# Will this change to a Trainium2 kernel pass its check?

The kernel runs 3 model parts in a row (pe, gru, lumina) on the 8 cores of one Trainium2 chip. It is written with Tile and Bass and kept as a source tree under src/, which a build step joins into one file. The check builds it, runs it in the instruction-level simulator with the race detector on, and compares the outputs with a reference. The source before the change passes.

## The change

~~~diff
--- a/src/pe/attention.py
+++ b/src/pe/attention.py
@@ -26,23 +26,31 @@
         turned = L.turn(row[64:65, P * i : P * i + P], f.low[:, u % 2, i : i + 1], after=[f.joined[u], *f.free[5]], mark=i == tiles - 1)
     f.row[u] = L.act("copy", out=f.kit.pe.q[h][64:65, at : at + n], in_=row[64:65, :n], after=[turned])
     f.free[5] = [f.row[u]]
-def scores(f, u, pair):
+def score(f, u, pair, i):
     L, pe = f.L, f.kit.pe
     c, h, at, n, tiles = unit(u)
-    slot, bank, free = f.scores.take()
-    for i in range(2):
-        key = P * (2 * pair + i)
-        mark = L.pe("matmul", bank[:, i, :n], lhsT=pe.k[h][:, key : key + P], rhs=pe.q[h][:, at : at + n], start=True, stop=True, after=[f.row[u], *free], mark=i == 1)
-    out = f.pT[:, u % 2, 2 * pair : 2 * pair + 2, :n]
-    f.exp[u] = L.act("activation", out=out, in_=bank[:, :, :n], func=ACTF.Exp, scale=SCALE, after=[mark, *f.mixed.get(u - 2, [])])
-    f.scores.give(slot, f.exp[u])
-def mix(f, u, i):
+    if i == 0:
+        f.slot = f.scores.take()
+    slot, bank, free = f.slot
+    key = P * (2 * pair + i)
+    mark = L.pe("matmul", bank[:, i, :n], lhsT=pe.k[h][:, key : key + P], rhs=pe.q[h][:, at : at + n], start=True, stop=True, after=[f.row[u], *free], mark=i == 1)
+    if i:
+        out = f.pT[:, u % 2, 2 * pair : 2 * pair + 2, :n]
+        f.exp[u] = L.act("activation", out=out, in_=bank[:, :, :n], func=ACTF.Exp, scale=SCALE, after=[mark, *f.mixed.get(u - 2, [])])
+        f.scores.give(slot, f.exp[u])
+def mix(f, u, i, part):
     c, h, at, n, tiles = unit(u)
+    if i >= tiles:
+        return
     done = f.mixed.setdefault(u, [])
-    if i >= tiles or len(done) > i:
-        return
-    pairs = [(f.pT[:, u % 2, t, P * i : P * i + P], f.kit.pe.v65[:, t, h, :]) for t in range(TILES)]
-    done.append(f.L.group(f.psum[:, 4, 65 * i : 65 * i + 65], pairs, after=[f.exp[u], f.ready[2, 2], *f.free[4]]))
+    half = TILES // 2
+    for t in range(half * part, half * part + half):
+        last = t == TILES - 1
+        lhsT, rhs = f.pT[:, u % 2, t, P * i : P * i + P], f.kit.pe.v65[:, t, h, :]
+        flags = dict(start=t == 0, stop=last, after=[f.exp[u], f.ready[2, 2], *f.free[4]], mark=last)
+        mark = f.L.pe("matmul", f.psum[:, 4, 65 * i : 65 * i + 65], lhsT=lhsT, rhs=rhs, **flags)
+    if part:
+        done.append(mark)
 def divide(f, u):
     L = f.L
     c, h, at, n, tiles = unit(u)
--- a/src/pe/front.py
+++ b/src/pe/front.py
@@ -43,11 +43,11 @@
     with f.L.section():
         f.L.act("preload_act_table_set", "natural_log_exp_and_others", mark=False)
         qkv.fill_rows(f)
+        qkv.fold_norm(f)
         norm.rows(f, (0, 1))
         norm.turn(f, 0)
         norm.turn(f, 1)
         norm.rows(f, (2, 3))
-        qkv.fold_norm(f)
         qkv.trig_tables(f)
         todo = _maxima(f)
         _project(f, 0, turn=(2, 3, 4, 5), stats=(4, 5))
@@ -66,16 +66,17 @@
         for _ in range(n if todo else 0):
             next(todo)
     at, n = CHUNKS[c]
-    for i in range(2):
+    order = (1, 0) if c == len(CHUNKS) - 1 else (0, 1)
+    for i in order:
         qkv.project(f, i, c)
         if (i, c) == (0, 0):
             qkv.join_bias(f)
         qkv.store_raw(f, i, c)
         between()
-    for i in range(2):
+    for j, i in enumerate(order):
         qkv.rotate(f, i, c)
         for t in range(n // P // 2):
-            qkv.values(f, c, n // P // 2 * i + t)
+            qkv.values(f, c, n // P // 2 * j + t)
             between(1 if n == 512 else 2)
     qkv.store_values(f, c)
     while turn:
@@ -94,6 +95,9 @@
             yield attention.scores_max(f, u, i, j)
         attention.join_max(f, u)
         late = u
+        if not u:
+            yield attention.place_max(f, late)
+            late = None
     yield attention.place_max(f, late)
     while True:
         yield None
@@ -104,21 +108,28 @@
         while u not in f.row:
             next(todo)
         for pair in range(TILES // 2):
-            attention.scores(f, u, pair)
-            for _ in range(AHEAD[u][pair]):
-                next(todo)
             if pair == 1 and u > 1 and u % HEADS:
                 attention.store(f, u - 2)
             if u in MOD_UNITS and pair == 0:
                 f.mod.piece(f.modbank, 3, f.free[4])
-            if u and pair >= 1:
-                attention.mix(f, u - 1, pair - 1)
+            steps = [lambda i=i: attention.score(f, u, pair, i) for i in range(2)]
+            if u and pair:
+                steps += [lambda i=i: attention.mix(f, u - 1, pair - 1, i) for i in range(2)]
+            _between(steps, todo, AHEAD[u][pair])
         if u:
             attention.divide(f, u - 1)
         if u == MOD_UNITS[-1]:
             f.free[4] = [f.mod.finish(f.modbank)]
     for i in range(attention.unit(last)[4]):
-        attention.mix(f, last, i)
+        attention.mix(f, last, i, 0)
+        attention.mix(f, last, i, 1)
     attention.divide(f, last)
     attention.store(f, last)
+def _between(steps, todo, n):
+    done = 0
+    for i, step in enumerate(steps):
+        step()
+        while done < n * (i + 1) // len(steps):
+            next(todo)
+            done += 1
 
--- a/src/pe/load.py
+++ b/src/pe/load.py
@@ -18,8 +18,7 @@
     pe.wqkv = [kit.arena.tile("pe_wqkv", [P, KD, 128], BF, i, 3) for i in range(3)]
     return [whole(tile, src) for tile, src in zip(pe.wqkv, srcs)]
 def first_weights(kit):
-    x = tokens(kit)
-    return x[:2] + head_weights(kit) + x[2:]
+    return head_weights(kit) + tokens(kit)
 def tokens(kit):
     rows = kit.ins["pe_x"][:, :].rearrange("(t p) f -> p t f", p=P)
     kit.pe.x = [kit.arena.tile("pe_x", [P, D], BF, t, TILES) for t in range(TILES)]
~~~

## Review

The change splits score and mix steps, moves fold_norm, the projection order, place_max and the load order. What does src/pe/attention.py hold before the change?

~~~text
$ cat -n src/pe/attention.py | sed -n '1,80p'
1	from src.common.names import ACTF, ALU, AX, P
2	from src.pe.config import CHUNKS, HEADS, SCALE, SPAN, TILES
3	UNITS = [(c, h) for c in (1, 2, 0) for h in range(HEADS)]
4	def unit(u):
5	    c, h = UNITS[u]
6	    at, n = CHUNKS[c]
7	    return c, h, at, n, n // P
8	def scores_max(f, u, i, j):
9	    L, pe = f.L, f.kit.pe
10	    c, h, at, n, tiles = unit(u)
11	    key, width = CHUNKS[j]
12	    slot, bank, free = f.smax.take()
13	    q = pe.q[h][:, at + P * i : at + P * i + P]
14	    mark = L.pe("matmul", bank[:, :width], lhsT=q, rhs=pe.k[h][:, key : key + width], start=True, stop=True, after=[f.ready[0, c], f.ready[1, j], f.filled, *free], mark=True)
15	    f.reduced[u] = L.dve("tensor_reduce", out=f.small[:, u % 2, i, j : j + 1], in_=bank[:, :width], axis=AX.X, op=ALU.max, after=[mark])
16	    f.smax.give(slot, f.reduced[u])
17	def join_max(f, u):
18	    tiles = unit(u)[4]
19	    out, parts = f.low[:, u % 2, :tiles], f.small[:, u % 2, :tiles, 0:3]
20	    f.joined[u] = f.L.dve("tensor_reduce", out=out, in_=parts, axis=AX.X, op=ALU.max, negate=True, after=[f.reduced[u]])
21	def place_max(f, u):
22	    L = f.L
23	    c, h, at, n, tiles = unit(u)
24	    row = f.bf16(5)
25	    for i in range(tiles):
26	        turned = L.turn(row[64:65, P * i : P * i + P], f.low[:, u % 2, i : i + 1], after=[f.joined[u], *f.free[5]], mark=i == tiles - 1)
27	    f.row[u] = L.act("copy", out=f.kit.pe.q[h][64:65, at : at + n], in_=row[64:65, :n], after=[turned])
28	    f.free[5] = [f.row[u]]
29	def scores(f, u, pair):
30	    L, pe = f.L, f.kit.pe
31	    c, h, at, n, tiles = unit(u)
32	    slot, bank, free = f.scores.take()
33	    for i in range(2):
34	        key = P * (2 * pair + i)
35	        mark = L.pe("matmul", bank[:, i, :n], lhsT=pe.k[h][:, key : key + P], rhs=pe.q[h][:, at : at + n], start=True, stop=True, after=[f.row[u], *free], mark=i == 1)
36	    out = f.pT[:, u % 2, 2 * pair : 2 * pair + 2, :n]
37	    f.exp[u] = L.act("activation", out=out, in_=bank[:, :, :n], func=ACTF.Exp, scale=SCALE, after=[mark, *f.mixed.get(u - 2, [])])
38	    f.scores.give(slot, f.exp[u])
39	def mix(f, u, i):
40	    c, h, at, n, tiles = unit(u)
41	    done = f.mixed.setdefault(u, [])
42	    if i >= tiles or len(done) > i:
43	        return
44	    pairs = [(f.pT[:, u % 2, t, P * i : P * i + P], f.kit.pe.v65[:, t, h, :]) for t in range(TILES)]
45	    done.append(f.L.group(f.psum[:, 4, 65 * i : 65 * i + 65], pairs, after=[f.exp[u], f.ready[2, 2], *f.free[4]]))
46	def divide(f, u):
47	    L = f.L
48	    c, h, at, n, tiles = unit(u)
49	    bank = f.psum[:, 4, : 65 * tiles].rearrange("p (t e) -> p t e", e=65)
50	    inverse = f.inverse[:, u % 2, :tiles]
51	    mark = L.dve("reciprocal", inverse, bank[:, :, 64], after=f.mixed[u])
52	    shape = [P, tiles, 64]
53	    out = f.mixn[:, c % 2, :tiles, 64 * h : 64 * h + 64]
54	    f.divided[u] = L.dve("tensor_tensor", out=out, in0=bank[:, :, 0:64], in1=inverse[:, :, None].to_broadcast(shape), op=ALU.mult, after=[mark])
55	    f.free[4] = [f.divided[u]]
56	def store(f, u):
57	    L = f.L
58	    c, h, at, n, tiles = unit(u)
59	    first = at // P
60	    bank = f.bf16(5)
61	    for i in range(tiles):
62	        mark = L.turn(bank[:, P * i : P * i + P], f.mixn[:, c % 2, i, :], after=[f.divided[u - 1], f.divided[u], *f.free[5]], mark=i == tiles - 1)
63	    src = bank[:, :n].rearrange("p (t s j) -> p s t j", s=8, j=SPAN)
64	    out = f.kit.pe.mixT[:, :, first : first + tiles, :]
65	    f.free[5] = [L.act("activation", out=out, in_=src, func=ACTF.Identity, bias=f.bias[:, 2:3], after=[mark])]
~~~

The lines show scores and mix as whole groups before the change, with bank 4 for mixes and bank 5 for turned maxima and store. Which yields, pools and orders does src/pe/front.py set around them?

~~~text
$ cat -n src/pe/front.py | sed -n '1,80p'
1	from src.common.lanes import Lanes, Ring
2	from src.common.names import BF, F32, P
3	from src.lumina.modulate import Modulation
4	from src.pe import attention, norm, qkv
5	from src.pe.config import CHUNKS, D, HEADS, KD, SPAN, T, TILES
6	UNITS = attention.UNITS
7	EARLY = 1
8	AHEAD = ((4, 3, 3, 3, 3), (3, 3, 3, 2, 2), (3, 3, 3, 2, 2), (2, 2, 1, 1, 1), (1, 1, 1, 1, 1), (0,) * 5)
9	MOD_UNITS = (1, 2, 3)
10	class Front:
11	    def __init__(self, kit):
12	        arena, pe = kit.arena, kit.pe
13	        self.kit, self.L = kit, Lanes(kit, "front")
14	        self.psum = arena.bank("pe_front", [P, 8, 512], F32)
15	        self.work = arena.tile("pe_stats", [P, TILES, 16], F32)
16	        nrm = arena.tile("pe_nrm", [P, 4, D], BF)
17	        self.nrm = Ring([nrm[:, i] for i in range(4)])
18	        self.hT = arena.tile("pe_hT", [P, KD, T], BF)
19	        self.raw = arena.tile("pe_raw", [P, 2, T], BF)
20	        turned = arena.tile("pe_turned", [P, 2, 2, 512], BF)
21	        self.turned = Ring([turned[:, i] for i in range(2)])
22	        self.bias, self.gain = arena.tile("pe_bias", [P, 3], F32), arena.tile("pe_gain", [P, KD], F32)
23	        self.cos, self.sin = arena.tile("pe_cos", [P, T], BF), arena.tile("pe_sin", [P, T], BF)
24	        self.pT = arena.tile("pe_pT", [P, 2, TILES, 512], BF)
25	        self.mixn = arena.tile("pe_mixn", [P, 2, 4, P], BF)
26	        self.small = arena.tile("pe_small", [P, 2, 4, 4], F32)
27	        self.low = arena.tile("pe_low", [P, 2, 4], BF)
28	        self.inverse = arena.tile("pe_inv", [P, 2, 4], F32)
29	        pe.mixT = arena.tile("pe_mixT", [P, 8, TILES, SPAN], BF)
30	        self.turn = Ring([self.bf16(0), self.bf16(1)])
31	        self.smax = Ring([self.psum[:, 6], self.psum[:, 7]])
32	        self.free = {bank: [] for bank in range(8)}
33	        self.stats, self.evac = {}, {}
34	        self.mod = Modulation(kit, self.L)
35	        self.modbank = self.psum[:, 4, 300:309]
36	        self.projected, self.ready = {}, {}
37	        self.reduced, self.joined, self.row, self.exp, self.mixed, self.divided = {}, {}, {}, {}, {}, {}
38	    def bf16(self, bank):
39	        return self.psum[:, bank].bitcast(BF)
40	def run(kit):
41	    f = Front(kit)
42	    qkv.head_tiles(f)
43	    with f.L.section():
44	        f.L.act("preload_act_table_set", "natural_log_exp_and_others", mark=False)
45	        qkv.fill_rows(f)
46	        norm.rows(f, (0, 1))
47	        norm.turn(f, 0)
48	        norm.turn(f, 1)
49	        norm.rows(f, (2, 3))
50	        qkv.fold_norm(f)
51	        qkv.trig_tables(f)
52	        todo = _maxima(f)
53	        _project(f, 0, turn=(2, 3, 4, 5), stats=(4, 5))
54	        _project(f, 1, turn=(6, 7, 8, 9), stats=(6, 7, 8, 9))
55	        f.free[4] = [f.mod.silu_of_condition(f.bf16(4), f.free[4])]
56	        _project(f, 2, todo=todo)
57	        _attend(f, todo)
58	    return f.mod
59	def _project(f, c, turn=(), todo=None, stats=()):
60	    turn = list(turn)
61	    for t in stats[::2]:
62	        norm.rows(f, (t, t + 1))
63	    def between(n=2):
64	        if turn:
65	            norm.turn(f, turn.pop(0))
66	        for _ in range(n if todo else 0):
67	            next(todo)
68	    at, n = CHUNKS[c]
69	    for i in range(2):
70	        qkv.project(f, i, c)
71	        if (i, c) == (0, 0):
72	            qkv.join_bias(f)
73	        qkv.store_raw(f, i, c)
74	        between()
75	    for i in range(2):
76	        qkv.rotate(f, i, c)
77	        for t in range(n // P // 2):
78	            qkv.values(f, c, n // P // 2 * i + t)
79	            between(1 if n == 512 else 2)
80	    qkv.store_values(f, c)
~~~

The listing stops at line 80, and the file may run on. How do the maxima generator and the attention loop continue from line 80?

~~~text
$ cat -n src/pe/front.py | sed -n '81,140p'
81	    while turn:
82	        norm.turn(f, turn.pop(0))
83	def _maxima(f):
84	    for u in range(EARLY):
85	        for j in range(2):
86	            for i in range(4):
87	                yield attention.scores_max(f, u, i, j)
88	    late = None
89	    for u, (c, _) in enumerate(UNITS):
90	        for n, (i, j) in enumerate((i, j) for i in range(CHUNKS[c][1] // P) for j in range(2 if u < EARLY else 0, 3)):
91	            if n == 3 and late is not None:
92	                yield attention.place_max(f, late)
93	                late = None
94	            yield attention.scores_max(f, u, i, j)
95	        attention.join_max(f, u)
96	        late = u
97	    yield attention.place_max(f, late)
98	    while True:
99	        yield None
100	def _attend(f, todo):
101	    f.scores = Ring([f.psum[:, 0:2], f.psum[:, 2:4]], [f.turn.free[0] + f.turn.free[1], f.free[2] + f.free[3]])
102	    last = len(UNITS) - 1
103	    for u in range(last + 1):
104	        while u not in f.row:
105	            next(todo)
106	        for pair in range(TILES // 2):
107	            attention.scores(f, u, pair)
108	            for _ in range(AHEAD[u][pair]):
109	                next(todo)
110	            if pair == 1 and u > 1 and u % HEADS:
111	                attention.store(f, u - 2)
112	            if u in MOD_UNITS and pair == 0:
113	                f.mod.piece(f.modbank, 3, f.free[4])
114	            if u and pair >= 1:
115	                attention.mix(f, u - 1, pair - 1)
116	        if u:
117	            attention.divide(f, u - 1)
118	        if u == MOD_UNITS[-1]:
119	            f.free[4] = [f.mod.finish(f.modbank)]
120	    for i in range(attention.unit(last)[4]):
121	        attention.mix(f, last, i)
122	    attention.divide(f, last)
123	    attention.store(f, last)
~~~

Before the change place_max for unit 0 comes after three scores_max of unit 1; the diff moves it ahead of them. Bank 4 is shared by mixes and modbank, and the projection of chunk 2 carries maxima. The hazards are bank 5 reuse, bank 4 groups, swapped chunk 2, fold_norm order and load order. What banks and free lists does src/pe/qkv.py use?

~~~text
$ cat -n src/pe/qkv.py | sed -n '1,80p'
1	from src.common.names import ACTF, ALU, BF, P
2	from src.pe.config import CHUNKS, HEADS, KD, T, TILES
3	def head_tiles(f):
4	    L, pe, arena = f.L, f.kit.pe, f.kit.arena
5	    pe.q = [arena.tile("pe_q", [P, T], BF, h, HEADS) for h in range(HEADS)]
6	    pe.k = [arena.tile("pe_k", [P, T], BF, h, HEADS) for h in range(HEADS)]
7	    pe.v65 = arena.tile("pe_v65", [P, TILES, HEADS, 65], BF)
8	def fill_rows(f):
9	    L, pe = f.L, f.kit.pe
10	    for tile in (*pe.k, *pe.q):
11	        zeros = L.dve("memset", tile[64:P, :], 0.0)
12	    L.dve("memset", pe.v65[:, :, :, 64:65], 1.0)
13	    for tile in pe.k:
14	        f.filled = L.pool("memset", tile[64:65, :], 1.0, after=[zeros])
15	def fold_norm(f):
16	    L, pe = f.L, f.kit.pe
17	    bank = f.psum[:, 5]
18	    f.weights = []
19	    wide = L.dve("tensor_copy", out=f.gain[:], in_=pe.first[:, 0])
20	    for i, w in enumerate(pe.wqkv):
21	        mark = L.group(bank[:, i : i + 1], [(w[:, k, :], pe.first[:, 1, k : k + 1]) for k in range(KD)])
22	        if i < 2:
23	            gain = pe.first[:, 0, :, None].to_broadcast([P, KD, P])
24	            done = L.dve("tensor_tensor", out=w[:], in0=w[:], in1=gain, op=ALU.mult, after=[mark])
25	        else:
26	            for k in range(KD):
27	                done = L.act("activation", out=w[:, k, :], in_=w[:, k, :], func=ACTF.Copy, scale=f.gain[:, k : k + 1], after=[mark, wide])
28	        f.weights.append(done)
29	    f.free[5] = [mark]
30	def join_bias(f):
31	    L, cols = f.L, f.kit.pe.cols
32	    bank = f.bf16(4)
33	    turned = L.turn(bank[:, : cols.n], cols.rows[:], after=f.free[4], mark=True)
34	    mark = L.dve("tensor_copy", out=cols.cols[:], in_=bank[:, : cols.n], after=[turned])
35	    for i, name in enumerate(("b_q", "b_k", "b_v")):
36	        done = L.dve("tensor_tensor", out=f.bias[:, i : i + 1], in0=f.psum[:, 5, i : i + 1], in1=cols.col(name), op=ALU.add, after=[mark, *f.free[5]])
37	    f.free[4], f.free[5] = [mark], [done]
38	    f.biased = done
39	def wide_trig(kit):
40	    pe = kit.pe
41	    pe.wide = kit.arena.tile("pe_trig128", [P, 2, TILES, HEADS, 32, 2], BF)
42	    for i in range(2):
43	        for h in range(HEADS):
44	            for two in range(2):
45	                kit.nc.gpsimd.tensor_copy(out=pe.wide[:, i, :, h, :, two], in_=pe.trig[:, i])
46	def trig_tables(f):
47	    L, wide = f.L, f.kit.pe.wide
48	    for i, table in enumerate((f.cos, f.sin)):
49	        banks = f.psum[:, (6, 2)[i] : (6, 2)[i] + 2].rearrange("p b n -> p (b n)").bitcast(BF)
50	        for t in range(TILES):
51	            mark = L.turn(banks[:, P * t : P * t + P], wide[:, i, t].rearrange("p h i two -> p (h i two)"), mark=t == TILES - 1)
52	        src = banks[:, :T].rearrange("f (t p) -> f p t", p=P)
53	        f.trig = L.act("copy", out=table[:].rearrange("f (p t) -> f p t", t=TILES), in_=src, after=[mark])
54	        for bank in range(2):
55	            f.free[(6, 2)[i] + bank] = [f.trig]
56	    f.smax.free = [f.free[6], f.free[7]]
57	def project(f, i, c):
58	    at, n = CHUNKS[c]
59	    bank = f.psum[:, 2 + i]
60	    tiles = [f.evac[t] for t in range(at // P, (at + n) // P)]
61	    pairs = [(f.kit.pe.wqkv[i][:, k, :], f.hT[:, k, at : at + n]) for k in range(KD)]
62	    f.projected[i] = f.L.group(bank[:, :n], pairs, after=[*tiles, f.weights[i], *f.free[2 + i]])
63	def store_raw(f, i, c):
64	    at, n = CHUNKS[c]
65	    out, bias = f.raw[:, i, at : at + n], f.bias[:, i : i + 1]
66	    done = f.L.act("activation", out=out, in_=f.psum[:, 2 + i, :n], func=ACTF.Identity, bias=bias, after=[f.projected[i], f.biased])
67	    f.free[2 + i] = [done]
68	def rotate(f, i, c):
69	    L, pe = f.L, f.kit.pe
70	    at, n = CHUNKS[c]
71	    cols = slice(at, at + n)
72	    (raw,) = f.free[2 + i]
73	    slot, work, free = f.turned.take()
74	    straight, crossed = work[:, 0], work[:, 1]
75	    bank = f.psum[:, 4]
76	    mark = L.pe("matmul", bank[:, :n], lhsT=f.kit.const.turn[:], rhs=f.raw[:, i, cols], start=True, stop=True, after=[raw, *f.free[4]], mark=True)
77	    a = L.dve("tensor_tensor", out=straight[:, :n], in0=f.raw[:, i, cols], in1=f.cos[:, cols], op=ALU.mult, after=[raw, f.trig, *free])
78	    b = L.dve("tensor_tensor", out=crossed[:, :n], in0=bank[:, :n], in1=f.sin[:, cols], op=ALU.mult, after=[mark, f.trig, *free])
79	    f.free[4] = [b]
80	    for h, out in enumerate((pe.q, pe.k)[i]):
~~~

The previous part of src/pe/qkv.py covers its lines to 80, and whether more lines follow is unknown. Which functions stand from line 81 on?

~~~text
$ cat -n src/pe/qkv.py | sed -n '81,150p'
81	        rows = slice(64 * h, 64 * h + 64)
82	        done = L.dve("tensor_tensor", out=out[0:64, cols], in0=straight[rows, :n], in1=crossed[rows, :n], op=ALU.add, after=[a, b])
83	    f.turned.give(slot, done)
84	    f.ready[i, c] = done
85	def values(f, c, i):
86	    L = f.L
87	    t = CHUNKS[c][0] // P + i
88	    pairs = [(f.hT[:, k, P * t : P * t + P], f.kit.pe.wqkv[2][:, k, :]) for k in range(KD)]
89	    f.values = L.group(f.psum[:, 5, P * i : P * i + P], pairs, after=[f.evac[t], f.weights[2], *f.free[5]])
90	def store_values(f, c):
91	    at, n = CHUNKS[c]
92	    tiles = n // P
93	    src = f.psum[:, 5, :n].rearrange("p (t h e) -> p t h e", t=tiles, h=HEADS)
94	    done = f.L.act("copy", out=f.kit.pe.v65[:, at // P : at // P + tiles, :, 0:64], in_=src, after=[f.values])
95	    f.free[5] = [done]
96	    f.ready[2, c] = done
~~~

The split mix replaces L.group by plain matmuls, so the meaning of mark and after matters. How does src/common/lanes.py turn marks and waits into semaphores?

~~~text
$ cat -n src/common/lanes.py | sed -n '1,80p'
1	from contextlib import contextmanager
2	ENGINES = ("tensor", "vector", "scalar", "gpsimd", "sync")
3	class Lanes:
4	    def __init__(self, kit, name):
5	        self.kit, self.name = kit, name
6	        self.sems = {e: kit.tc.alloc_semaphore(f"{name}_{e}") for e in ENGINES[:4]}
7	        self.count = dict.fromkeys(ENGINES, 0)
8	        self.seen = {(a, b): 0 for a in ENGINES for b in ENGINES}
9	        self.last, self.unmarked = {}, {e: set() for e in ENGINES}
10	        self.extra = []
11	    @contextmanager
12	    def section(self):
13	        done = {}
14	        with self.kit.tc.tile_critical(name=self.name, done=done):
15	            yield self
16	            for tensor, marks in self.last.items():
17	                for engine, n in marks.items():
18	                    done.setdefault((self.sems[engine], n), []).append(self.kit.arena.placed[tensor][:])
19	            for key, tile in self.extra:
20	                done.setdefault(key, []).append(tile[:])
21	            assert not any(self.unmarked.values()), f"unmarked at the end: {self.unmarked}"
22	    def _waits(self, engine, after):
23	        need = {}
24	        for other, n in after:
25	            if n > self.seen[engine, other]:
26	                need[other] = max(n, need.get(other, 0))
27	        for other, n in need.items():
28	            self.seen[engine, other] = n
29	        return list(need.items())
30	    def _emit(self, engine, method, after, mark, operands, args, kwargs):
31	        waits = self._waits(engine, after)
32	        issuer = getattr(self.kit.nc, engine)
33	        attach = 0 if engine == "tensor" else 1
34	        for other, n in waits[attach:]:
35	            issuer.wait_ge(self.sems[other], n)
36	        ins = getattr(issuer, method)(*args, **kwargs)
37	        for other, n in waits[:attach]:
38	            ins.wait_op(self.sems[other], n, "sem-ge")
39	        names = self.unmarked[engine]
40	        names.update(ap.tensor.name for ap in (*args, *kwargs.values(), *operands) if hasattr(ap, "tensor"))
41	        if not mark:
42	            return None
43	        ins.then_inc(self.sems[engine], 1)
44	        self.count[engine] += 1
45	        for name in names:
46	            self.last.setdefault(name, {})[engine] = self.count[engine]
47	        names.clear()
48	        return (engine, self.count[engine])
49	    def pe(self, method, *args, after=(), mark=False, **kwargs):
50	        return self._emit("tensor", method, after, mark, (), args, kwargs)
51	    def dve(self, method, *args, after=(), mark=True, **kwargs):
52	        return self._emit("vector", method, after, mark, (), args, kwargs)
53	    def act(self, method, *args, after=(), mark=True, **kwargs):
54	        return self._emit("scalar", method, after, mark, (), args, kwargs)
55	    def pool(self, method, *args, after=(), mark=True, **kwargs):
56	        after = [*after, ("gpsimd", self.count["gpsimd"])]
57	        return self._emit("gpsimd", method, after, mark, (), args, kwargs)
58	    def sp(self, method, *args, after=(), **kwargs):
59	        for other, n in self._waits("sync", after):
60	            self.kit.nc.sync.wait_ge(self.sems[other], n)
61	        return getattr(self.kit.nc.sync, method)(*args, **kwargs)
62	    def group(self, out, pairs, after=(), **kwargs):
63	        pairs = list(pairs)
64	        for i, (lhsT, rhs) in enumerate(pairs):
65	            last = i == len(pairs) - 1
66	            mark = self.pe("matmul", out, lhsT=lhsT, rhs=rhs, start=i == 0, stop=last, after=after if i == 0 else (), mark=last, **kwargs)
67	        return mark
68	    def turn(self, out, in_, after=(), mark=False):
69	        rows, base = in_.shape[0], in_.base_partition()
70	        ident = self.kit.const.ident[base : base + rows, base : base + rows]
71	        return self.pe("transpose", out=out, in_=in_, identity=ident, after=after, mark=mark)
72	class Ring:
73	    def __init__(self, bufs, free=None):
74	        self.bufs = bufs
75	        self.free = free or [[] for _ in bufs]
76	        self.at = -1
77	    def take(self):
78	        self.at = (self.at + 1) % len(self.bufs)
79	        return self.at, self.bufs[self.at], self.free[self.at]
80	    def give(self, at, *marks):
~~~

The lines show explicit waits on banks 2 to 5 in qkv and per-engine counts in Lanes; the chunk 2 swap keeps keyed waits. The load list is reordered in the change, so the place of the tiles and DMA queues decides that hazard. What does src/pe/load.py hold around first_weights?

~~~text
$ cat -n src/pe/load.py | sed -n '1,60p'
1	from concourse import bass
2	from src.common.columns import Columns
3	from src.common.names import BF, P
4	from src.common.stream import whole
5	from src.pe.config import D, FF, HALF, KD, KF, SPAN, TILES, VECTORS
6	def first_loads(kit):
7	    nc, ins, pe, arena = kit.nc, kit.ins, kit.pe, kit.arena
8	    pe.trig = arena.tile("pe_trig", [P, 2, TILES, 32], BF)
9	    for i, name in enumerate(("pe_cos", "pe_sin")):
10	        nc.scalar.dma_start(out=pe.trig[:, i], in_=ins[name][:, :].rearrange("(p t) i -> p t i", p=P))
11	    pe.first = arena.tile("pe_first", [P, 2, KD], BF)
12	    for i, name in enumerate(("pe_g_a", "pe_b_a")):
13	        nc.scalar.dma_start(out=pe.first[:, i], in_=ins[name][:].rearrange("(p k) -> p k", k=KD))
14	    pe.cols = Columns(nc, arena, nc.scalar, "pe_rows", "pe_cols", [(v, ins[f"pe_{v}"]) for v in VECTORS])
15	def head_weights(kit):
16	    pe = kit.pe
17	    srcs = [kit.ins[f"pe_w_{w}"][:, :].rearrange("(p k) n -> p k n", k=KD) for w in "qkv"]
18	    pe.wqkv = [kit.arena.tile("pe_wqkv", [P, KD, 128], BF, i, 3) for i in range(3)]
19	    return [whole(tile, src) for tile, src in zip(pe.wqkv, srcs)]
20	def first_weights(kit):
21	    x = tokens(kit)
22	    return x[:2] + head_weights(kit) + x[2:]
23	def tokens(kit):
24	    rows = kit.ins["pe_x"][:, :].rearrange("(t p) f -> p t f", p=P)
25	    kit.pe.x = [kit.arena.tile("pe_x", [P, D], BF, t, TILES) for t in range(TILES)]
26	    return [whole(x, rows[:, t]) for t, x in enumerate(kit.pe.x)]
27	def own_rows(kit, pid):
28	    pe = kit.pe
29	    pe.xown = kit.arena.tile("pe_xown", [HALF, 2, D], BF)
30	    src = kit.ins["pe_x"][:, :].rearrange("(t s j) f -> s t j f", s=8, j=SPAN)
31	    parts = []
32	    for t in range(TILES):
33	        half, at = divmod(t * SPAN, HALF)
34	        parts.append((pe.xown[at : at + SPAN, half], src[bass.ds(pid, 1), t].rearrange("s j f -> (s j) f")))
35	    return [(pe.xown, parts)]
36	def early_weights(kit):
37	    pe = kit.pe
38	    pe.wo = kit.arena.tile("pe_wo", [P, KD, D], BF)
39	    pe.wup = []
40	    return [whole(pe.wo, kit.ins["pe_w_o"][:, :].rearrange("(k p) n -> p k n", p=P))] + up_weights(kit, "pe_wup", 0)
41	def up_weights(kit, buf, first):
42	    up = kit.ins["pe_w_up"][:, :].rearrange("(k p) n -> p k n", p=P)
43	    n = FF // 4
44	    tiles = [kit.arena.tile(buf, [P, KD, n], BF, i, 2) for i in range(2)]
45	    kit.pe.wup += tiles
46	    return [whole(t, up[:, :, n * i : n * i + n]) for i, t in enumerate(tiles, first)]
47	def late_weights(kit):
48	    ins, pe, arena = kit.ins, kit.pe, kit.arena
49	    down = ins["pe_w_down"][:, :].rearrange("(k p) n -> p k n", p=P)
50	    n = KF // 8
51	    pe.wdown = [arena.tile("pe_wdown", [P, n, D], BF, i, 8) for i in range(8)]
52	    out = [whole(t, down[:, n * i : n * i + n]) for i, t in enumerate(pe.wdown)]
53	    return out
~~~

The loads returned by first_weights pass through src/common/stream.py. How does that module assign loads to queues, pieces and semaphores?

~~~text
$ cat -n src/common/stream.py | sed -n '1,80p'
1	from src.common.names import nbytes
2	PIECE = 4096
3	class Stream:
4	    def __init__(self, kit, queue, depth):
5	        self.kit, self.queue, self.n = kit, queue, 0
6	        self.ring = [kit.tc.alloc_semaphore(f"stream{i}") for i in range(depth)]
7	    def load(self, items, queue=None, depth=None):
8	        ring = self.ring[:depth]
9	        for tile, parts in items:
10	            pieces = [piece for part in parts for piece in _pieces(*part)]
11	            for first in range(0, len(pieces), len(ring)):
12	                self._start(tile, pieces[first : first + len(ring)], queue or self.queue, ring)
13	    def _start(self, tile, pieces, queue, ring):
14	        sems = [ring[(self.n + i) % len(ring)] for i in range(len(pieces))]
15	        self.n += len(pieces)
16	        with self.kit.tc.tile_critical(name=f"load{self.n}", done={(sem, 16): [tile[:]] for sem in sems}):
17	            for sem, (out, src) in zip(sems, pieces):
18	                queue.dma_start(out=out, in_=src).then_inc(sem, 16)
19	    def load_in(self, L, items, after):
20	        n = 0
21	        for tile, parts in items:
22	            for part in parts:
23	                for out, src in _pieces(*part):
24	                    sem = self.ring[n]
25	                    n += 1
26	                    L.sp("dma_start", out=out, in_=src, after=after).then_inc(sem, 16)
27	                    L.extra.append(((sem, 16), tile))
28	def _pieces(out, src):
29	    if len(out.shape) < 3:
30	        return [(out, src)]
31	    _, k, n = out.shape
32	    row = n * nbytes(out.dtype)
33	    if k * row <= PIECE:
34	        return [(out, src)]
35	    step = max(1, PIECE // row)
36	    return [(out[:, i : min(i + step, k)], src[:, i : min(i + step, k)]) for i in range(0, k, step)]
37	def whole(tile, src):
38	    return tile, [(tile[:], src)]
~~~

Bank 4 columns 300 to 308 belong to the modulation while mixes use the same bank. What does src/lumina/modulate.py do in silu_of_condition, piece and finish?

~~~text
$ cat -n src/lumina/modulate.py | sed -n '1,70p'
1	from src.common.names import ACTF, ALU, BF, F32, P
2	from src.lumina.config import KD, MOD_TILES, MODS
3	class Modulation:
4	    def __init__(self, kit, L):
5	        arena = kit.arena
6	        self.kit, self.L, self.m = kit, L, 0
7	        self.work = arena.tile("lu_silu", [P, 3, KD], F32)
8	        self.silu = arena.tile("lu_silub", [P, KD], BF)
9	        self.own = arena.tile("lu_modown", [P, MOD_TILES], F32)
10	    def silu_of_condition(self, bank, after):
11	        L, cols = self.L, self.kit.lumina.cols
12	        turned = L.turn(bank[:, : cols.n], cols.rows[:], after=after, mark=True)
13	        read = L.dve("tensor_copy", out=cols.cols[:], in_=bank[:, : cols.n], after=[turned])
14	        cond = cols.cols_of("cond")
15	        a, b, s = (self.work[:, i, :] for i in range(3))
16	        low = L.dve("tensor_scalar_min", a, cond, 0.0, after=[read])
17	        high = L.dve("tensor_scalar_max", b, cond, 0.0)
18	        low = L.act("activation", out=a, in_=a, func=ACTF.Exp, after=[low])
19	        high = L.act("activation", out=b, in_=b, func=ACTF.Exp, scale=-1.0, after=[high])
20	        mark = L.dve("tensor_tensor", out=b, in0=a, in1=b, op=ALU.add, after=[low, high])
21	        mark = L.dve("reciprocal", b, b, after=[mark])
22	        mark = L.dve("tensor_tensor", out=s, in0=a, in1=b, op=ALU.mult, after=[mark])
23	        self.ready = L.dve("tensor_tensor", out=self.silu[:], in0=s, in1=cond, op=ALU.mult, after=[mark])
24	        return read
25	    def piece(self, bank, n, after):
26	        w = self.kit.lumina.wmod
27	        for m in range(self.m, self.m + n):
28	            pairs = [(w[:, k, P * m : P * m + P], self.silu[:, k : k + 1]) for k in range(KD)]
29	            self.mark = self.L.group(bank[:, m : m + 1], pairs, after=[self.ready, *after])
30	        self.m += n
31	    def finish(self, bank):
32	        assert self.m == MOD_TILES
33	        return self.L.dve("tensor_tensor", out=self.own[:], in0=bank, in1=self.kit.lumina.cols.cols_of("b_mod"), op=ALU.add, after=[self.mark])
34	    def gather(self):
35	        lu = self.kit.lumina
36	        lu.mods = self.kit.arena.tile("lu_mods", [P, 8, MOD_TILES], F32)
37	        self.kit.exchange.gather(lu.mods[:], self.own[:], "R p m -> S p R m")
38	def gains(L):
39	    lu = L.kit.lumina
40	    lu.more = L.kit.arena.tile("lu_more", [P, 2, KD], F32)
41	    return lambda: [L.dve("tensor_scalar_add", lu.more[:, i, :], mod(L.kit, m), 1.0) for i, m in enumerate((1, 4))]
42	def mod(kit, m):
43	    assert 0 <= m < MODS
44	    return kit.lumina.mods[:].rearrange("p r i -> p (r i)")[:, KD * m : KD * m + KD]
~~~

The counts of generator steps in chunk 2 depend on the chunk sizes. What values do CHUNKS, TILES and HEADS have in src/pe/config.py?

~~~text
$ cat -n src/pe/config.py | sed -n '1,30p'
1	from src.common.names import SHARD8
2	T, D, DH, FF = 1280, 1024, 64, 4096
3	EPS = 1e-5
4	HEADS = 2
5	TILES, KD, KF = T // 128, D // 128, FF // 128
6	SPAN = 16
7	OWN = TILES * SPAN
8	HALF = OWN // 2
9	FREE_TILES = 4
10	CHUNKS = ((0, 256), (256, 512), (768, 512))
11	SCALE = 0.125
12	SHARDS = {
13	    "pe_w_q": (None, SHARD8),
14	    "pe_w_k": (None, SHARD8),
15	    "pe_w_v": (None, SHARD8),
16	    "pe_b_q": (SHARD8,),
17	    "pe_b_k": (SHARD8,),
18	    "pe_b_v": (SHARD8,),
19	}
20	VECTORS = ("b_q", "b_k", "b_v", "b_o", "ls_a", "g_m", "b_m", "b_up", "b_down", "ls_m")
~~~

Stream gives each piece of a load a ring semaphore with done value 16, and CHUNKS are 256, 512, 512, so chunk 2 takes 8 generator steps (4 plus 4). The split mix leaves a bank 4 accumulation open while other matmuls run. Which pages in docs/ say what start=True does to neighbouring PSUM bytes and whether groups may interleave?

~~~text
$ grep -rnE 'start=True|interleav.*(matmul|group|accum)|accumulation group|pending.zero|zero region' docs
(library or docs, not printed)
~~~

Generator steps write banks 5, 6, 7, never bank 4 in the read lines. The grep had pointed to docs/trainium-docs/memories/02-psum.md, lines 124 to 173, on zero regions and the group check. What does the group check refuse?

~~~text
$ cat -n docs/trainium-docs/memories/02-psum.md | sed -n '124,175p'
(library or docs, not printed)
~~~

Line 169 of 02-psum.md says that the simulator's group check, for matmuls without skip_group_check=True, allows one open group per bank and quadrant. The open question for the run: does the changed kernel keep every group, wait and generator step in order?

## Verdict

1. The change splits score and mix around generator steps, places unit 0's maxima sooner, swaps q and k in chunk 2, and moves fold_norm and its loads forward.
2. Main risk, bank 4: a mix group now stays open while next(todo) runs. By AHEAD, a step falls inside an open group at pairs 1 and 2 of units 1 and 2, and there it is a scores_max into bank 6 or 7 (front.py 31); the place_max steps into bank 5 (attention.py 24) fall elsewhere. mod.piece runs at pair 0 and the mixes at pairs 1 to 4, those of the last unit after the loop, each closed before the next. free[4] makes a new group wait for rotate's product at first, later for divide or finish.
3. Bank 5: chunk 2 takes 4 + 4 = 8 steps, which are the 2 x 4 early maxima. place_max(0) comes 5 steps later, after store_values, and waits for free[5].
4. Row 64 of q[0] is written after turned, which follows unit 0's scores_max on the tensor engine. low is rewritten after reduced[u], behind the earlier turn.
5. exp waits for mixed[u-2], whose marks come with the last matmul; PE order covers the unmarked ones. Both score matmuls carry the slot's waits.
6. Chunk 2 swap: banks 2 + i, ready[i, c] and free[4] are keyed or chained; join_bias stays in chunk 0.
7. fold_norm: weights, mark and wide are explicit waits; it uses bank 5, norm.turn banks 0 and 1.
8. Loads: 13 single pieces as before, so later semaphores keep their places.
9. Waits point to earlier emitted work, so no cycle is seen.

Forecast: passes.

## The check

~~~text
tile_stack_pe_gru_lumina.py: 45 modules, 1821 lines
Relative error of output 0 in the simulator: 2.964e-03
Relative error of output 1 in the simulator: 3.948e-03
Relative error of output 2 in the simulator: 4.400e-03
1 passed
~~~

## What the pass rests on

The run passed with relative errors up to 4.400e-03, so the groups, waits and steps kept their order in this run. This trial takes the free[4] wait from the split mix matmuls. Does anything else still order the mixes of a unit behind the divide that reads bank 4?

The list free[4] makes each mix matmul into bank 4 wait until the last listed reader has read that bank: rotate for unit 0, later divide of the previous unit or finish of the modulation. Without it, mix of unit 3, issued in unit 4 from pair 1 on, has ahead of it no mod.piece and no store that would wait for the vector engine. The divide of unit 2 can then still read columns 0 to 259 while the tensor engine overwrites them, so the race detector should report a RaceCondition on pe_front.

~~~diff
--- a/src/pe/attention.py
+++ b/src/pe/attention.py
@@ -47,7 +47,7 @@
     for t in range(half * part, half * part + half):
         last = t == TILES - 1
         lhsT, rhs = f.pT[:, u % 2, t, P * i : P * i + P], f.kit.pe.v65[:, t, h, :]
-        flags = dict(start=t == 0, stop=last, after=[f.exp[u], f.ready[2, 2], *f.free[4]], mark=last)
+        flags = dict(start=t == 0, stop=last, after=[f.exp[u], f.ready[2, 2]], mark=last)
         mark = f.L.pe("matmul", f.psum[:, 4, 65 * i : 65 * i + 65], lhsT=lhsT, rhs=rhs, **flags)
     if part:
         done.append(mark)
~~~

The build should succeed and the simulator should stop with a RaceCondition in bank 4 of pe_front, between a mix matmul of unit 3 on the tensor engine and the vector engine's divide of unit 2.

~~~text
tile_stack_pe_gru_lumina.py: 45 modules, 1821 lines
E   concourse.bass_interp.WorkerRaceCondition: Worker process crashed during simulation: 1 (exit code 1), 2 (exit code 1), 3 (exit code 1), 4 (exit code 1), 5 (exit code 1), 6 (exit code 1), 7 (exit code 1), 8 (exit code 1)
E   Worker 1 raised bass_rust.PsumBankConflict: PSUM bank conflict (core 0): PE WRITE(pe_front_0_271) and the earlier DVE READ(pe_front_0_271) both use PSUM bank 4, partitions 0-31, and nothing orders them: the earlier instruction is DVE instruction #157 and engine PE is only synchronized with DVE instructions through #153. Two engines may not access one 2048-byte PSUM bank within the same 32-partition quadrant at the same time, reads included and whether or not their bytes overlap (here partitions 0-127 on DVE and 0-127 on PE): the bank is one single-ported RAM per partition and the hardware does not arbitrate. On trn2 the NEFF runs to completion and NRT reports TRAINIUM_NC_ERROR_TYPE_PSUM_COLLISION (NRT_EXEC_COMPLETED_WITH_ERR, code 1004), a colliding read can return corrupted data and a colliding Activation or DVE write is mostly dropped; measured for every pairing of a PE write, an Activation read or write and a DVE read or write in one block, clean across quadrants and across banks. Order the two with a semaphore wait, or put them on different banks. (neuron-cc's scheduler fence
E   Prior Instruction I-1224 : DVE TensorTensor out=[dt.float32@lu_modown_289_set:[[9, 128], [1, 9]]] in=[dt.float32@pe_front_0_271_set+2348:[[4096, 128], [1, 9]], dt.float32@lu_cols_208_set+12:[[21, 128], [1, 9]]] op=AluOpType.add  update:S[front_vector]++1 layer=timed_kernel
E   Current Instruction I-1235 :  PE Matmult out=[dt.float32@pe_front_0_271_set+2048:[[4096, 128], [1, 65]]] in=[dt.bfloat16@pe_v65_294_set+65:[[1300, 128], [1, 65]], dt.bfloat16@pe_pT_281_set+5120:[[10240, 128], [1, 128]]] start_tensor_calc=True stop_tensor_calc=False tile_size=(128, 128) tile_position=(0, 0)  layer=timed_kernel
E   Prior READ AP: PhysicalAccessPattern(ap=[[4096, 128], [1, 9]], offset=2348, dtype=dt.float32, dynamic_ap_info=None, memref='pe_front_0_271', memsetref='pe_front_0_271_set', shape_register=None, bass_ap=None)
E   Current WRITE AP: PhysicalAccessPattern(ap=[[4096, 128], [1, 65]], offset=2048, dtype=dt.float32, dynamic_ap_info=None, memref='pe_front_0_271', memsetref='pe_front_0_271_set', shape_register=None, bass_ap=None)
E   Prior Instruction Traceback:
E     File "test_sim_stack_pe_gru_lumina.py", line 1161, in test_tile_stack_pe_gru_lumina
E       _rtest()
E     File "test_sim_stack_pe_gru_lumina.py", line 867, in test_tile_stack_pe_gru_lumina
E       _ret = tile_stack_pe_gru_lumina_kernel(tc, ins, outs)
E     File "src/main.py:20, in tile_stack_pe_gru_lumina_kernel
E       schedule__run(kit)
E     File "src/schedule.py:19, in schedule__run
E       schedule__pe_layer(kit)
E     File "src/schedule.py:31, in schedule__pe_layer
E       mod = pe_front__run(kit)
E     File "src/pe/front.py:57, in pe_front__run
E       pe_front___attend(f, todo)
E     File "src/pe/front.py:122, in pe_front___attend
E       f.free[4] = [f.mod.finish(f.modbank)]
E     File "src/lumina/modulate.py:33, in finish
E       return self.L.dve("tensor_tensor", out=self.own[:], in0=bank, in1=self.kit.lumina.cols.cols_of("b_mod"), op=common_names__ALU.add, after=[self.mark])
E     File "src/common/lanes.py:52, in dve
E       return self._emit("vector", method, after, mark, (), args, kwargs)
E     File "src/common/lanes.py:36, in _emit
E       ins = getattr(issuer, method)(*args, **kwargs)
E   Current Instruction Traceback:
E     File "test_sim_stack_pe_gru_lumina.py", line 1161, in test_tile_stack_pe_gru_lumina
E       _rtest()
E     File "test_sim_stack_pe_gru_lumina.py", line 867, in test_tile_stack_pe_gru_lumina
E       _ret = tile_stack_pe_gru_lumina_kernel(tc, ins, outs)
E     File "src/main.py:20, in tile_stack_pe_gru_lumina_kernel
E       schedule__run(kit)
E     File "src/schedule.py:19, in schedule__run
E       schedule__pe_layer(kit)
E     File "src/schedule.py:31, in schedule__pe_layer
E       mod = pe_front__run(kit)
E     File "src/pe/front.py:57, in pe_front__run
E       pe_front___attend(f, todo)
...
E       return self._emit("tensor", method, after, mark, (), args, kwargs)
E     File "src/common/lanes.py:36, in _emit
E       ins = getattr(issuer, method)(*args, **kwargs)
E   (The other workers' errors are in this exception's `raised`, and on stderr.)
1 failed
~~~

## Why

In src/pe/attention.py both halves of a split mix write bank 4 of pe_front and wait for f.free[4]; after the loop's pass for unit 3 that list holds the mark of finish in src/lumina/modulate.py. The changed kernel passed; without f.free[4] on the mix matmuls it failed. The runs do not isolate the generator steps between the halves, the reordered loads, fold_norm, the chunk 2 swap or the earlier place_max.

The try's forecast slipped in naming the divide of unit 2 as reader: worker 1 reported, as a PsumBankConflict, a mix matmul at offset 2048 against finish's read at offset 2348.

Carry away: mixes that waited for the last listed vector-engine reader of bank 4 held, and with that wait removed from the split version a mix met finish's read, though their columns differ.

Read before the verdict: src/pe/attention.py:1-80, src/pe/front.py:1-80, src/pe/front.py:81-140, src/pe/qkv.py:1-80, src/pe/qkv.py:81-150, src/common/lanes.py:1-80, src/pe/load.py:1-60, src/common/stream.py:1-80, src/lumina/modulate.py:1-70, src/pe/config.py:1-30, docs/trainium-docs/memories/02-psum.md:124-175.
